# Will this change to a Trainium2 kernel pass its check?

The kernel runs 3 model parts in a row (ast, owsm, falcon3) on the 8 cores of one Trainium2 chip. It is written with Tile and Bass and kept as a source tree under src/, which a build step joins into one file. The check builds it, runs it in the instruction-level simulator with the race detector on, and compares the outputs with a reference. The source before the change passes.

## The change

~~~diff
--- a/src/ast/enter.py
+++ b/src/ast/enter.py
@@ -5,6 +5,8 @@
 BANK = 2
 def clear(k):
     k.pool.wait_ge(k.s.const, 3)
+    k.pool.memset(k.t.k[:], 0.0).then_inc(k.s.const, 1)
+    k.pool.wait_ge(k.s.const, 4)
     for layer in range(cfg.LAYERS):
         mem = k.pool.memset(getattr(k.t, f"a{layer}_o")[64:128, 1::2, :], 0.0)
     mem.then_inc(k.s.const, 1)
--- a/src/ast/layer.py
+++ b/src/ast/layer.py
@@ -6,30 +6,37 @@
 def wait_loads(k, engine, layer, first, count):
     for i in range(cfg.FIRST_LOAD + cfg.LOADS * layer + first, cfg.FIRST_LOAD + cfg.LOADS * layer + first + count):
         engine.wait_ge(k.s.ring[i % RING], 16 * (i // RING + 1))
-def fold_qkv(k, layer, pid):
+def _qkv(k, layer):
     t = k.t
+    at, g = cfg.bias_col(layer, 0), cfg.G_A + 6 * layer
+    return getattr(t, f"a{layer}_qkv"), t.vec0[:, g:g + 6], t.vec0[:, cfg.B_Q + layer:cfg.ROWS:2], t.bias[:, at:at + 3]
+def _up(k, layer):
+    t = k.t
+    at, g, own = cfg.bias_col(layer, 3), cfg.G_M + 6 * layer, cfg.B_UP + 3 * layer
+    return getattr(t, f"a{layer}_up"), t.vec0[:, g:g + 6], t.vec0[:, own:own + 3], t.bias[:, at:at + 3]
+def fold_products(k, layer, banks):
+    t = k.t
+    k.pe.wait_ge(k.s.pick, layer + 1)
+    b = cfg.B_A + 6 * layer
+    fold.products(k, _qkv(k, layer)[0], cfg.TILES, 3, t.vec0b[:, b:b + 6], banks[0])
+    wait_loads(k, k.pe, layer, cfg.UP, 1)
+    b = cfg.B_M + 6 * layer
+    fold.products(k, _up(k, layer)[0], cfg.TILES, 3, t.vec0b[:, b:b + 6], banks[1])
+def fold_finish(k, layer, banks):
+    for i, what in enumerate((_qkv, _up)):
+        w, gain, own, out = what(k, layer)
+        fold.finish(k, w, cfg.TILES, 3, gain, own, out, banks[i], 2 * layer + i)
+def pick(k, layer, pid):
     wait_loads(k, k.dve, layer, cfg.QKV, 3)
     enter.pick(k, layer, pid)
-    k.pe.wait_ge(k.s.pick, layer + 1)
-    at = cfg.bias_col(layer, 0)
-    a, b = cfg.G_A + 6 * layer, cfg.B_A + 6 * layer
-    fold.fold(k, getattr(t, f"a{layer}_qkv"), cfg.TILES, 3, t.vec0[:, a:a + 6], t.vec0b[:, b:b + 6],
-              t.vec0[:, cfg.B_Q + layer:cfg.ROWS:2], t.bias[:, at:at + 3], (3, 5)[layer], 2 * layer)
-def fold_up(k, layer):
-    t = k.t
-    wait_loads(k, k.pe, layer, cfg.UP, 1)
-    at = cfg.bias_col(layer, 3)
-    g, b, own = cfg.G_M + 6 * layer, cfg.B_M + 6 * layer, cfg.B_UP + 3 * layer
-    fold.fold(k, getattr(t, f"a{layer}_up"), cfg.TILES, 3, t.vec0[:, g:g + 6], t.vec0b[:, b:b + 6],
-              t.vec0[:, own:own + 3], t.bias[:, at:at + 3], (3, 5)[layer], 2 * layer + 1)
 def center(k, layer, c, half):
     at = 4 * layer + 2 * half + c + 1
-    norm.center(k, c, cfg.TILES, (4, 5)[c] if half == 0 else (6, 1)[c], 14 * layer + 7 * half, at, at, (0, 2)[half])
+    norm.center(k, c, cfg.TILES, (4, 5)[c] if half == 0 else (6, 1)[c], 14 * layer + 7 * half, at, at)
 def scale(k, layer, c, half):
     t = k.t
     e = cfg.EXCHANGES * layer + 4 * half + c
     norm.scale(k, c, cfg.TILES, (4, 5)[c] if half == 0 else (6, 1)[c], 14 * layer + 7 * half, t.eps[:, 0:1],
-               (t.an0, t.an1)[c], (t.ag0, t.ag1)[c], e, e - 4 if e >= 4 else None, (0, 2)[half])
+               (t.an0, t.an1)[c], (t.ag0, t.ag1)[c], e, e - 4 if e >= 4 else None)
 def carry(k, layer, half):
     at = (cfg.B_O, cfg.B_DOWN)[half] + 6 * layer
     for c in range(2):
@@ -43,33 +50,33 @@
     elif layer == 0:
         k.pe.wait_ge(s.fin, 3)
     project.project(k, c, getattr(t, f"a{layer}_qkv"), (t.ag0, t.ag1)[c], cfg.TILES, ((6, 7, 0), (1, 2, 3))[c], t.bias[:, at:at + 3],
-                    cfg.EXCHANGES * layer + c, 6 * layer, 4 * layer)
+                    cfg.EXCHANGES * layer + c, 6 * layer, 6 * layer)
 def attend(k, layer):
     t, s = k.t, k.s
     e = cfg.EXCHANGES * layer
     at = cfg.bias_col(layer, 2)
-    project.turn_v(k, 4, 4 * layer, layer)
+    project.turn_v(k, 4, 6 * layer, layer)
     mixes = (t.mixs0, t.mixs1)
     def send(c):
         mix = mixes[c][:].rearrange("p (s t) -> p s t", s=8)
         exchange.scatter(k, e + 2 + c, (t.mixg0, t.mixg1)[c][:], mix, "R p S t -> S p R t")
     for i in (2, 3, 6, 7):
         k.act.wait_ge(s.sent[i], 16 * layer)
-    attention.attention(k, t.bias[:, at:at + 1], 10 * layer, 2 * layer + 2, 4 * layer + 4, layer + 1,
+    attention.attention(k, t.bias[:, at:at + 1], 10 * layer, 2 * layer + 2, 6 * layer + 6, layer + 1,
                         lambda i: mixes[i // 3][:, i % 3 * 128:i % 3 * 128 + 128], {3: lambda: send(0), 5: lambda: send(1)},
-                        lambda step: None)
+                        lambda step: warm.warm(k, 7, 4 if step == 1 else 1))
 def mix_out(k, layer, c, tiles):
     t, s = k.t, k.s
     got, width = (t.mixg0, t.mixg1)[c], (48, 32)[c]
     mm = local.product(k, getattr(t, f"a{layer}_o"), got, 8, tiles, width, (7, 0)[c])
     if cfg.TILES - 1 in tiles:
         mm.then_inc(s.acc, 1)
-def between(k, layer):
+def between(k, layer, before, beside):
     s = k.s
     e = cfg.EXCHANGES * layer
     wait_loads(k, k.pe, layer, cfg.O_EVEN, 2)
-    warm.warm(k, 2, 8)
     k.pe.wait_ge(s.mix, 5 * layer + 5)
+    before()
     k.pe.wait_ge(s.arr[e + 2], 16)
     mix_out(k, layer, 0, range(0, 6))
     residual.add(k, 0, cfg.TILES, 7, 4 * layer + 1, 4 * layer + 1)
@@ -80,6 +87,7 @@
     mix_out(k, layer, 1, range(3, 6))
     residual.add(k, 1, cfg.TILES, 0, 4 * layer + 2, 4 * layer + 2)
     center(k, layer, 1, 1)
+    beside()
     scale(k, layer, 1, 1)
     carry(k, layer, 1)
     k.act.preload_act_table(AF.Gelu_apprx_tanh)
@@ -105,7 +113,7 @@
 def close_chunk(k, layer, c):
     mlp.sums(k, c, cfg.TILES, (2, 3)[c], cfg.EXCHANGES * layer + 6 + c)
     residual.add(k, c, cfg.TILES, (2, 3)[c], 4 * layer + 3 + c, 4 * layer + 3 + c)
-def layer(k, n, pid, late, ahead):
+def layer(k, n, late, before, beside, ahead):
     k.pe.wait_ge(k.s.da, 6 * n)
     k.pe.wait_ge(k.s.dd, 6 * n)
     for c in range(2):
@@ -115,13 +123,10 @@
         scale(k, n, c, 0)
     late()
     carry(k, n, 0)
-    if n == 0:
-        fold_qkv(k, 0, pid)
-        fold_up(k, 0)
     for c in range(2):
         project_chunk(k, n, c)
     attend(k, n)
-    between(k, n)
+    between(k, n, before, beside)
     ahead()
     for c in range(2):
         feed_chunk(k, n, c)
--- a/src/common/arena.py
+++ b/src/common/arena.py
@@ -31,7 +31,6 @@
     "ag0": (GATHER, [8, 6, 48], BF16),
     "ag1": (GATHER + 6144, [8, 6, 32], BF16),
     "q": (WORK, [640], BF16),
-    "k": (WORK + 1280, [640], BF16),
     "v": (WORK + 2560, [5, 128], BF16),
     "p": (WORK + 3840, [3, 640], BF16),
     "pt": (WORK + 7680, [3, 640], BF16),
@@ -44,6 +43,7 @@
     "hid": (WORK, [3, 640], BF16),
     "psrc0": (WORK + 3840, [8, 384], BF16),
     "psrc1": (WORK + 9984, [8, 256], BF16),
+    "k": (BRANCH + 20480, [2, 640], BF16),
     "vt": (INBOX, [640], BF16),
     "pdst0": (INBOX, [8, 384], BF16),
     "pdst1": (INBOX + 6144, [8, 256], BF16),
@@ -88,8 +88,8 @@
     "f_src": (BRANCH + 12512, [16, 96], BF16),
     "f_dst": (BRANCH + 15584, [2, 8, 96], BF16),
     "f_fin": (BRANCH + 18656, [2, 96], BF16),
-    "f_row": (BRANCH + 19040, [2, 128], BF16),
-    "f_all": (BRANCH + 19552, [8, 2, 128], BF16),
+    "f_row": (BRANCH + 23040, [2, 128], BF16),
+    "f_all": (BRANCH + 23552, [8, 2, 128], BF16),
     "f_gu0": (W_AST + 22528, [7, 2048], BF16),
     "f_gu1": (W_OWSM, [2, 2048], BF16),
     "f_gu2": (W_OWSM + 26624, [3, 2048], BF16),
--- a/src/common/attention.py
+++ b/src/common/attention.py
@@ -4,12 +4,11 @@
 HALF = 320
 def _scores(k, u, u0, posb):
     t, s = k.t, k.s
-    h = slice(u % 2 * 64, u % 2 * 64 + 64)
-    i = u // 2
+    h, i = u % 2, u // 2
     if u >= 2:
         k.pe.wait_ge(s.m if posb else s.p, u0 + u - 1)
     for half in range(2):
-        mm = k.pe.matmul(t.ps[:, u % 2 * 2 + half, 0:HALF], t.q[h, i * 128:(i + 1) * 128], t.k[h, half * HALF:(half + 1) * HALF],
+        mm = k.pe.matmul(t.ps[:, u % 2 * 2 + half, 0:HALF], t.q[:, i * 128:(i + 1) * 128], t.k[:, h, half * HALF:(half + 1) * HALF],
                          start=True, stop=True)
     mm.then_inc(s.s, 1)
 def _maximum(k, u, u0, posb):
--- a/src/common/fold.py
+++ b/src/common/fold.py
@@ -1,14 +1,13 @@
 from src.common.kit import OP
-def fold(k, w, tiles, parts, gain, bias, own, out, bank, i):
-    s, ps = k.s, k.t.ps
-    if i:
-        k.pe.wait_ge(s.fin, 2 * i - 1)
+def products(k, w, tiles, parts, bias, bank):
     for j in range(parts):
         for f in range(tiles):
-            mm = k.pe.matmul(ps[:, bank, j:j + 1], w[:, f, j * 128:(j + 1) * 128], bias[:, f:f + 1], start=f == 0, stop=f == tiles - 1)
-    mm.then_inc(s.fold, 1)
+            mm = k.pe.matmul(k.t.ps[:, bank, j:j + 1], w[:, f, j * 128:(j + 1) * 128], bias[:, f:f + 1], start=f == 0, stop=f == tiles - 1)
+    mm.then_inc(k.s.fold, 1)
+def finish(k, w, tiles, parts, gain, own, out, bank, i):
+    s = k.s
     k.dve.wait_ge(s.fold, i + 1)
-    k.dve.tensor_tensor(out, ps[:, bank, 0:parts], own, OP.add).then_inc(s.fin, 1)
+    k.dve.tensor_tensor(out, k.t.ps[:, bank, 0:parts], own, OP.add).then_inc(s.fin, 1)
     for f in range(tiles):
         mul = k.dve.tensor_scalar(w[:, f, :], w[:, f, :], gain[:, f:f + 1], None, OP.mult)
     mul.then_inc(s.fin, 1)
--- a/src/common/norm.py
+++ b/src/common/norm.py
@@ -1,7 +1,7 @@
-from src.common import exchange, warm
+from src.common import exchange
 from src.common.kit import AF, OP, WIDTH, bcast, own
 STEPS = 7
-def center(k, c, tiles, bank, n0, x0, r0, spare, src=None):
+def center(k, c, tiles, bank, n0, x0, r0, src=None):
     t, s = k.t, k.s
     w = WIDTH[c]
     total = t.ps[:, bank, 0:w]
@@ -10,7 +10,6 @@
     for f in range(tiles):
         mm = k.pe.matmul(total, t.ones[:], xb[:, f, :], start=f == 0, stop=f == tiles - 1)
     mm.then_inc(s.norm[c], 1)
-    warm.warm(k, spare, 3)
     k.dve.wait_ge(s.res, r0)
     k.dve.wait_ge(s.norm[c], n0 + 1)
     k.dve.scalar_tensor_tensor(d, bcast(total, 1, tiles), -1.0 / (tiles * 128), x, OP.mult, OP.add).then_inc(s.norm[c], 1)
@@ -20,7 +19,7 @@
     x, old = (own(a[:, 0:tiles, :], c) for a in (k.t.x, src or k.t.x))
     k.pool.wait_ge(k.s.norm[c], n0 + 2)
     k.pool.tensor_tensor(x, old, bcast(bias, 2, WIDTH[c]), OP.add).then_inc(k.s.bres, 1)
-def scale(k, c, tiles, bank, n0, eps, n, g, e, before, spare):
+def scale(k, c, tiles, bank, n0, eps, n, g, e, before):
     t, s = k.t, k.s
     w = WIDTH[c]
     total = t.ps[:, bank, 64:64 + w]
@@ -30,7 +29,6 @@
     for f in range(tiles):
         mm = k.pe.matmul(total, t.ones[:], sq[:, f, :], start=f == 0, stop=f == tiles - 1)
     mm.then_inc(s.norm[c], 1)
-    warm.warm(k, spare, 3)
     k.act.wait_ge(s.norm[c], n0 + 4)
     k.act.activation(log, total, AF.Ln, bias=eps, scale=1.0 / (tiles * 128)).then_inc(s.norm[c], 1)
     k.act.wait_ge(s.norm[c], n0 + 5)
--- a/src/common/project.py
+++ b/src/common/project.py
@@ -15,13 +15,15 @@
         q, got = t.q[:].rearrange("p (r t) -> p r t", t=OWN)[:, :, lo:lo + WIDTH[c]], blocks(got[:, ::-1], c)
     k.dve.tensor_scalar(q, got, bias[:, 0:1], 0.125, OP.add, OP.mult).then_inc(s.qin, 1)
     k.act.wait_ge(s.prj, j0 + 3 * c + 2)
-    k.act.activation(spread(t.k[:], c), blocks(t.ps[:, banks[1], 0:COLS[c]], c), AF.Identity, bias=bias[:, 1:2]).then_inc(s.kin, 1)
+    for h in range(2):
+        half = slice(64 * h, 64 * h + 64)
+        k.act.activation(spread(t.k[half, h, :], c), blocks(t.ps[half, banks[1], 0:COLS[c]], c), AF.Identity, bias=bias[half, 1:2]).then_inc(s.kin, 1)
     k.act.wait_ge(s.prj, j0 + 3 * c + 3)
     k.act.activation(spread(t.vt[:], c), blocks(t.ps[:, banks[2], 0:COLS[c]], c), AF.Copy).then_inc(s.kin, 1)
 def turn_v(k, bank, k0, v0):
     t, s = k.t, k.s
     ps = half_words(t, bank)[:, 0:640]
-    k.pe.wait_ge(s.kin, k0 + 4)
+    k.pe.wait_ge(s.kin, k0 + 6)
     for i in range(5):
         mm = k.pe.transpose(ps[:, i * 128:(i + 1) * 128], t.vt[:, i * 128:(i + 1) * 128], t.ident[:])
     mm.then_inc(s.vturn, 1)
--- a/src/owsm/config.py
+++ b/src/owsm/config.py
@@ -12,7 +12,7 @@
 ACC = BRES = 8
 NORM0 = 28
 FOLDS = 4
-PRJ, QIN, KIN, VIN = 12, 4, 8, 2
+PRJ, QIN, KIN, VIN = 12, 4, 12, 2
 UNITS = 20
 UP, DOWN = 12, 24
 
--- a/src/owsm/layer.py
+++ b/src/owsm/layer.py
@@ -16,8 +16,8 @@
 def first_norm(k, c):
     t = k.t
     k.dve.wait_ge(k.s.sent[5], 32)
-    norm.center(k, c, cfg.TILES, (4, 5)[c], cfg.NORM0, 9 + c, 8, 7, t.xb)
-    norm.scale(k, c, cfg.TILES, (4, 5)[c], cfg.NORM0, t.eps[:, 0:1], (t.on0, t.on1)[c], (t.og0, t.og1)[c], cfg.NORM + c, 12 + c, 7)
+    norm.center(k, c, cfg.TILES, (4, 5)[c], cfg.NORM0, 9 + c, 8, t.xb)
+    norm.scale(k, c, cfg.TILES, (4, 5)[c], cfg.NORM0, t.eps[:, 0:1], (t.on0, t.on1)[c], (t.og0, t.og1)[c], cfg.NORM + c, 12 + c)
 def projections(k):
     t, s = k.t, k.s
     for c in range(2):
@@ -49,7 +49,7 @@
             conv.merge_conv(k, 1, 1, 7, 1, ((s.wa, 1),))
     wait_loads(k, k.dve, cfg.POS, 2)
     bias = t.bias[:, cfg.QKV_BIAS + 2:cfg.QKV_BIAS + 3]
-    attention.attention(k, bias, cfg.UNITS, cfg.QIN + 2, cfg.KIN + 4, cfg.VIN + 1,
+    attention.attention(k, bias, cfg.UNITS, cfg.QIN + 2, cfg.KIN + 6, cfg.VIN + 1,
                         lambda i: t.mixs[:, 513 - 128 * i:641 - 128 * i], {5: lambda: att.send(k)}, lambda step: None, t.hank, beside)
 def merge_branches(k):
     t, s = k.t, k.s
@@ -67,8 +67,8 @@
 def second_norm(k, c):
     t = k.t
     merge.add(k, c, cfg.ACC + 1, cfg.BRES + 2)
-    norm.center(k, c, cfg.TILES, (6, 7)[c], cfg.NORM0 + 7, cfg.XB + 1 + c, cfg.RES + 1 + c, 4)
-    norm.scale(k, c, cfg.TILES, (6, 7)[c], cfg.NORM0 + 7, t.eps[:, 0:1], (t.on0, t.on1)[c], (t.og0, t.og1)[c], cfg.NORM_M + c, cfg.NORM + c, 4)
+    norm.center(k, c, cfg.TILES, (6, 7)[c], cfg.NORM0 + 7, cfg.XB + 1 + c, cfg.RES + 1 + c)
+    norm.scale(k, c, cfg.TILES, (6, 7)[c], cfg.NORM0 + 7, t.eps[:, 0:1], (t.on0, t.on1)[c], (t.og0, t.og1)[c], cfg.NORM_M + c, cfg.NORM + c)
 def feed_chunk(k, c):
     t, s = k.t, k.s
     if c == 0:
@@ -110,12 +110,13 @@
 def rest(k):
     t, s = k.t, k.s
     merge_branches(k)
+    setup.fold_products(k, 6, 3)
     for c in range(2):
         second_norm(k, c)
     for c in range(2):
         norm.carry(k, c, cfg.TILES, cfg.NORM0 + 7, t.vec1[:, cfg.B_MDOWN:cfg.B_MDOWN + 8])
     k.act.preload_act_table(AF.Silu)
-    setup.fold_weights(k, 6, 2)
+    setup.fold_finish(k, 6, 3)
     k.pe.wait_ge(s.fin, 13)
     warm.warm(k, 2, 8)
     feed_chunk(k, 0)
--- a/src/owsm/setup.py
+++ b/src/owsm/setup.py
@@ -19,16 +19,21 @@
     for i, at in enumerate((cfg.B_O, cfg.B_O, cfg.B_OUT, cfg.B_OUT)):
         op = k.dve.tensor_scalar(t.bmask[:, i, :], t.vec1[:, at:at + 8], t.edge[:, i % 2:i % 2 + 1], None, OP.mult)
     op.then_inc(k.s.dg, 1)
-def fold_weights(k, which, bank):
+def _parts(k, which):
     t = k.t
-    w, parts, gain, bias, own, out, first, count = {
+    return {
         4: (t.o_qkv, 3, cfg.G_A, cfg.B_A, cfg.B_Q, cfg.QKV_BIAS, cfg.QKV, 3),
         5: (t.o_in, 2, cfg.G_G, cfg.B_G, cfg.B_IN, cfg.IN_BIAS, cfg.IN, 1),
         6: (t.o_mup, 2, cfg.G_M, cfg.B_M, cfg.B_MUP, cfg.MUP_BIAS, cfg.MUP, 1),
     }[which]
+def fold_products(k, which, bank):
+    w, parts, _, bias, _, _, first, count = _parts(k, which)
     wait_loads(k, k.pe, first, count)
-    fold.fold(k, w, cfg.TILES, parts, t.vec1[:, gain:gain + 8], t.vec1b[:, bias:bias + 8], t.vec1[:, own:own + parts],
-              t.bias[:, out:out + parts], bank, which)
+    fold.products(k, w, cfg.TILES, parts, k.t.vec1b[:, bias:bias + 8], bank)
+def fold_finish(k, which, bank):
+    t = k.t
+    w, parts, gain, _, own, out, _, _ = _parts(k, which)
+    fold.finish(k, w, cfg.TILES, parts, t.vec1[:, gain:gain + 8], t.vec1[:, own:own + parts], t.bias[:, out:out + parts], bank, which)
 def diagonals(k):
     t = k.t
     for i in range(40):
--- a/src/schedule.py
+++ b/src/schedule.py
@@ -21,23 +21,27 @@
     k.y0 = nc.dram_tensor("y0_all", [640, 768], BF16)
     k.y1 = nc.dram_tensor("y1_all", [640, 1024], BF16)
     return k
-def prepare_second(k, pid):
-    ast_layer.fold_qkv(k, 1, pid)
-    ast_layer.fold_up(k, 1)
+def columns_of_owsm(k):
+    setup.columns(k, 4, ast_cfg.ROW_LOADS + owsm_cfg.ROW_LOADS, 3)
+def products_of_owsm(k):
+    setup.fold_products(k, 4, 4)
+    setup.fold_products(k, 5, 5)
 def prepare_owsm(k):
-    setup.columns(k, 5, ast_cfg.ROW_LOADS + owsm_cfg.ROW_LOADS, 3)
     setup.masks(k)
-    for i in (4, 5):
-        setup.fold_weights(k, i, 5)
+    setup.fold_finish(k, 4, 4)
+    setup.fold_finish(k, 5, 5)
     setup.diagonals(k)
 def end_section(k, i):
     for engine in (k.pe, k.act, k.dve, k.pool):
         engine.drain().then_inc(k.s.end[i], 1)
-def first_columns(k):
+def first_weights(k, pid):
+    ast_layer.pick(k, 0, pid)
     k.pe.wait_ge(k.s.rows, 16 * ast_cfg.ROW_LOADS)
     vectors.to_columns(k, k.t.rows0, ast_cfg.ROWS, 3, k.t.vec0, k.t.vec0b, 0)
     for engine in (k.pe, k.dve, k.pool):
         engine.wait_ge(k.s.vec, 3)
+    ast_layer.fold_products(k, 0, (3, 1))
+    ast_layer.fold_finish(k, 0, (3, 1))
 def start(k, pid, pid_dve):
     s = k.s
     stream.issue_rows(k, k.act, ast_plan.rows(k, pid))
@@ -46,9 +50,10 @@
     ast_enter.clear(k)
     ast_enter.enter(k)
     for engine in (k.pe, k.act, k.dve, k.pool):
-        engine.wait_ge(s.const, 4)
-    ast_layer.layer(k, 0, pid_dve, lambda: first_columns(k), lambda: prepare_second(k, pid_dve))
-    ast_layer.layer(k, 1, pid_dve, lambda: None, lambda: prepare_owsm(k))
+        engine.wait_ge(s.const, 5)
+    ast_layer.layer(k, 0, lambda: first_weights(k, pid_dve), lambda: ast_layer.pick(k, 1, pid_dve),
+                    lambda: ast_layer.fold_products(k, 1, (4, 5)), lambda: ast_layer.fold_finish(k, 1, (4, 5)))
+    ast_layer.layer(k, 1, lambda: None, lambda: columns_of_owsm(k), lambda: products_of_owsm(k), lambda: prepare_owsm(k))
     owsm_layer.begin(k)
 def gates(k):
     s = k.s
@@ -92,9 +97,9 @@
         every(*small, *heads, *own, *mlp, "vec*", "edge", "bmask", "rows*", "an*", "ag*", "mixs0", "mixs1", "mixg0", "mixg1", "xrow", "stage",
               "yrow", "a0_*", "a1_*", "on*", "og*", "mixs", "bsrc", "diag", "hank", "o_qkv", "o_in", "o_mup", "o_mdown", "o_out", "o_o"),
         every(*small, *heads, "edge", "bmask", "vec2", "yrow", "og*", "mixs", "mixg", "bsrc", "bdst", "cg", "gu", "gated", "pair", "gstat", "sb", "wpair",
-              "hank", "diag", "mdiag", "o_qkv", "o_in", "o_out", "o_merge", "f_gu0") + [k.y0[:, :]],
+              "hank", "diag", "mdiag", "o_qkv", "o_in", "o_out", "o_merge", "f_gu0", "f_gu1") + [k.y0[:, :]],
         every(*small, *own, *mlp, "vec1b", "edge", "bmask", "on*", "og*", "mixg", "pair", "wpair", "mdiag", "o_o", "o_merge", "o_mup", "o_mdown",
-              "f_gu1", "f_gu2", "f_gu3", "f_part", "f_got", "f_tile", "f_y"),
+              "f_gu2", "f_gu3", "f_part", "f_got", "f_tile", "f_y"),
         every("ident", "ones", "vec2", "eps", "ps", "x", "xb", "pdst*", "yrow", "f_y", "f_h", "f_sq", "f_log", "f_rms", "f_gate", "f_act", "f_up", "f_hid",
               "f_gu*", "f_down") + [k.y1[:, :]],
         every("ident", "ps", "f_hid", "f_down", "f_tile", "f_src", "f_dst", "f_fin", "f_row", "f_all"),
--- a/src/traffic.py
+++ b/src/traffic.py
@@ -21,15 +21,16 @@
     sp, s = k.sp, k.s
     loads = owsm_plan.loads(k)
     sp.wait_ge(s.arr[18], 16)
-    nxt = stream.issue(k, loads[10:11], nxt)
+    nxt = stream.issue(k, loads[10:12], nxt)
     sp.wait_ge(s.arr[20], 16)
-    nxt = stream.issue(k, loads[11:12] + f3_plan.gate_up(k, 0, 7), nxt)
+    sp.wait_ge(s.prj, 18)
+    nxt = stream.issue(k, f3_plan.gate_up(k, 0, 9), nxt)
     sp.wait_ge(s.arr[16], 16)
     return nxt
 def rest(k, nxt):
     sp, s = k.sp, k.s
     sp.wait_ge(s.arr[21], 16)
-    nxt = stream.issue(k, f3_plan.gate_up(k, 7, 12), nxt)
+    nxt = stream.issue(k, f3_plan.gate_up(k, 9, 12), nxt)
     sp.wait_ge(s.arr[24], 16)
     return stream.issue(k, f3_plan.gate_up(k, 12, 16), nxt)
 def gates(k, nxt):
~~~

## Review

The change gives tile k a place in the BRANCH region at offset 20480 with 2 by 640 elements. What other tiles of src/common/arena.py lie in those bytes, and what do the region constants equal?

~~~text
$ cat -n src/common/arena.py | sed -n '1,80p'
1	from types import SimpleNamespace
2	from src.common.kit import BF16, F32
3	SMALL, OWN_AT, GATHER, WORK, INBOX, BRANCH, W_AST, W_OWSM, SIZE = 0, 4608, 13568, 23808, 38016, 48256, 76128, 128352, 212608
4	PLACES = {
5	    "ident": (0, [128], BF16),
6	    "ones": (256, [128], BF16),
7	    "vec0": (512, [84], F32),
8	    "vec0b": (864, [84], BF16),
9	    "vec1": (1056, [104], F32),
10	    "vec1b": (1472, [104], BF16),
11	    "vec2": (1696, [104], F32),
12	    "bias": (2112, [32], F32),
13	    "edge": (2240, [4], F32),
14	    "eps": (2272, [2], F32),
15	    "rows0": (2304, [128], BF16),
16	    "rows1": (2560, [128], BF16),
17	    "rows2": (2816, [128], BF16),
18	    "nmax": (3072, [4], F32),
19	    "rsum": (3104, [4], F32),
20	    "rinv": (3136, [4], F32),
21	    "lnv": (3168, [88], F32),
22	    "rstd": (3520, [88], F32),
23	    "mixq": (3872, [2, 128], BF16),
24	    "bmask": (4384, [4, 8], F32),
25	    "x": (OWN_AT, [8, 80], F32),
26	    "c": (OWN_AT + 2560, [8, 80], F32),
27	    "sq": (OWN_AT + 5120, [8, 80], BF16),
28	    "xb": (OWN_AT + 6400, [8, 80], BF16),
29	    "an0": (OWN_AT + 7680, [6, 48], BF16),
30	    "an1": (OWN_AT + 8256, [6, 32], BF16),
31	    "ag0": (GATHER, [8, 6, 48], BF16),
32	    "ag1": (GATHER + 6144, [8, 6, 32], BF16),
33	    "q": (WORK, [640], BF16),
34	    "k": (WORK + 1280, [640], BF16),
35	    "v": (WORK + 2560, [5, 128], BF16),
36	    "p": (WORK + 3840, [3, 640], BF16),
37	    "pt": (WORK + 7680, [3, 640], BF16),
38	    "mixs0": (WORK + 11520, [384], BF16),
39	    "mixs1": (WORK + 12288, [256], BF16),
40	    "mixg0": (WORK + 12864, [8, 48], BF16),
41	    "mixg1": (WORK + 13632, [8, 32], BF16),
42	    "mixs": (WORK + 11520, [642], BF16),
43	    "mixg": (WORK + 12864, [8, 82], BF16),
44	    "hid": (WORK, [3, 640], BF16),
45	    "psrc0": (WORK + 3840, [8, 384], BF16),
46	    "psrc1": (WORK + 9984, [8, 256], BF16),
47	    "vt": (INBOX, [640], BF16),
48	    "pdst0": (INBOX, [8, 384], BF16),
49	    "pdst1": (INBOX + 6144, [8, 256], BF16),
50	    "xrow": (BRANCH, [768], BF16),
51	    "stage": (BRANCH + 1536, [6, 3, 192], BF16),
52	    "yrow": (BRANCH + 10464, [1024], BF16),
53	    "on0": (OWN_AT + 7680, [8, 48], BF16),
54	    "on1": (OWN_AT + 8448, [8, 32], BF16),
55	    "og0": (GATHER, [8, 8, 48], BF16),
56	    "og1": (GATHER + 6144, [8, 8, 32], BF16),
57	    "cg": (INBOX + 1280, [8, 86], F32),
58	    "gu": (INBOX + 4032, [8, 86], BF16),
59	    "gated": (INBOX + 5408, [8, 82], BF16),
60	    "pair": (INBOX + 6720, [16, 82], BF16),
61	    "gstat": (INBOX + 9344, [2, 86], F32),
62	    "sb": (BRANCH, [2, 640], F32),
63	    "bsrc": (BRANCH + 5120, [2, 646], BF16),
64	    "bdst": (BRANCH + 7712, [8, 2, 86], BF16),
65	    "hank": (BRANCH + 12512, [2, 1152], BF16),
66	    "wpair": (BRANCH + 25312, [16, 80], BF16),
67	    "diag": (W_AST, [40, 128], BF16),
68	    "mdiag": (W_AST + 10240, [48, 128], BF16),
69	    "o_qkv": (W_OWSM, [8, 384], BF16),
70	    "o_in": (W_OWSM + 6144, [8, 256], BF16),
71	    "o_o": (W_OWSM + 10240, [8, 1024], BF16),
72	    "o_out": (W_OWSM + 26624, [8, 1024], BF16),
73	    "o_merge": (W_OWSM + 43008, [16, 1024], BF16),
74	    "o_mup": (W_OWSM + 75776, [8, 256], BF16),
75	    "o_mdown": (W_OWSM + 79872, [2, 1024], BF16),
76	    "f_part": (BRANCH, [8, 96], BF16),
77	    "f_got": (BRANCH + 1536, [8, 96], BF16),
78	    "f_tile": (BRANCH + 3072, [96], BF16),
79	    "f_y": (GATHER, [8, 96], BF16),
80	    "f_h": (GATHER + 1536, [16, 96], BF16),
~~~

Line 34 of src/common/arena.py still has the old k at WORK + 1280; the diff puts the new k at BRANCH bytes 20480 to 23040, which by lines 65 and 66 is past hank (12512 to 17120) and below wpair (from 25312). Which tiles do lines 80 to 119 add to the BRANCH, WORK and W_AST regions?

~~~text
$ cat -n src/common/arena.py | sed -n '80,119p'
80	    "f_h": (GATHER + 1536, [16, 96], BF16),
81	    "f_sq": (GATHER + 4608, [8, 96], BF16),
82	    "f_log": (GATHER + 6144, [96], F32),
83	    "f_rms": (GATHER + 6528, [96], F32),
84	    "f_gate": (BRANCH + 3264, [2, 192], F32),
85	    "f_act": (BRANCH + 4800, [2, 192], F32),
86	    "f_up": (BRANCH + 6336, [2, 192], F32),
87	    "f_hid": (BRANCH + 7872, [8, 96], BF16),
88	    "f_src": (BRANCH + 12512, [16, 96], BF16),
89	    "f_dst": (BRANCH + 15584, [2, 8, 96], BF16),
90	    "f_fin": (BRANCH + 18656, [2, 96], BF16),
91	    "f_row": (BRANCH + 19040, [2, 128], BF16),
92	    "f_all": (BRANCH + 19552, [8, 2, 128], BF16),
93	    "f_gu0": (W_AST + 22528, [7, 2048], BF16),
94	    "f_gu1": (W_OWSM, [2, 2048], BF16),
95	    "f_gu2": (W_OWSM + 26624, [3, 2048], BF16),
96	    "f_gu3": (W_OWSM + 10240, [4, 2048], BF16),
97	    "f_down": (W_OWSM + 43008, [8, 2048], BF16),
98	    "a0_qkv": (W_AST, [6, 384], BF16),
99	    "a0_o": (W_AST + 4608, [8, 768], BF16),
100	    "a0_up": (W_AST + 16896, [6, 384], BF16),
101	    "a0_down": (W_AST + 21504, [3, 768], BF16),
102	    "a1_qkv": (W_AST + 26112, [6, 384], BF16),
103	    "a1_o": (W_AST + 30720, [8, 768], BF16),
104	    "a1_up": (W_AST + 43008, [6, 384], BF16),
105	    "a1_down": (W_AST + 47616, [3, 768], BF16),
106	}
107	def place(nc):
108	    nc.alloc_sbuf_tensor("slab", [128, SIZE // 2], BF16)
109	    start = nc.sbuf_base - SIZE
110	    t = SimpleNamespace()
111	    for name, (offset, shape, dtype) in PLACES.items():
112	        setattr(t, name, nc.alloc_sbuf_tensor_at(name, [128, *shape], dtype, offset=start + offset))
113	    t.ps = nc.alloc_psum_tensor("banks", [128, 8, 512], F32)
114	    return t
115	def half_words(t, bank):
116	    return t.ps[:, bank, :].bitcast(BF16)
117	def touched(t, *names):
118	    hit = lambda name: any(name == x or x.endswith("*") and name.startswith(x[:-1]) for x in names)
119	    return [x[:] for name, x in vars(t).items() if hit(name)]
~~~

Lines 88 to 97 show f_all and f_row of BRANCH and f_gu1 at W_OWSM over o_qkv and the head of o_in; nothing else printed lies at 20480 to 23040 apart from the old f_all place, which the change moves. Hazards so far: f_gu1 overwriting o_qkv or o_in, banks of the folds. Which banks do center, scale and project of src/ast/layer.py use in the old source?

~~~text
$ cat -n src/ast/layer.py | sed -n '1,70p'
1	from src.ast import config as cfg
2	from src.ast import enter
3	from src.common import attention, exchange, fold, local, mlp, norm, project, residual, warm
4	from src.common.kit import AF, EXP_SET
5	from src.common.stream import RING
6	def wait_loads(k, engine, layer, first, count):
7	    for i in range(cfg.FIRST_LOAD + cfg.LOADS * layer + first, cfg.FIRST_LOAD + cfg.LOADS * layer + first + count):
8	        engine.wait_ge(k.s.ring[i % RING], 16 * (i // RING + 1))
9	def fold_qkv(k, layer, pid):
10	    t = k.t
11	    wait_loads(k, k.dve, layer, cfg.QKV, 3)
12	    enter.pick(k, layer, pid)
13	    k.pe.wait_ge(k.s.pick, layer + 1)
14	    at = cfg.bias_col(layer, 0)
15	    a, b = cfg.G_A + 6 * layer, cfg.B_A + 6 * layer
16	    fold.fold(k, getattr(t, f"a{layer}_qkv"), cfg.TILES, 3, t.vec0[:, a:a + 6], t.vec0b[:, b:b + 6],
17	              t.vec0[:, cfg.B_Q + layer:cfg.ROWS:2], t.bias[:, at:at + 3], (3, 5)[layer], 2 * layer)
18	def fold_up(k, layer):
19	    t = k.t
20	    wait_loads(k, k.pe, layer, cfg.UP, 1)
21	    at = cfg.bias_col(layer, 3)
22	    g, b, own = cfg.G_M + 6 * layer, cfg.B_M + 6 * layer, cfg.B_UP + 3 * layer
23	    fold.fold(k, getattr(t, f"a{layer}_up"), cfg.TILES, 3, t.vec0[:, g:g + 6], t.vec0b[:, b:b + 6],
24	              t.vec0[:, own:own + 3], t.bias[:, at:at + 3], (3, 5)[layer], 2 * layer + 1)
25	def center(k, layer, c, half):
26	    at = 4 * layer + 2 * half + c + 1
27	    norm.center(k, c, cfg.TILES, (4, 5)[c] if half == 0 else (6, 1)[c], 14 * layer + 7 * half, at, at, (0, 2)[half])
28	def scale(k, layer, c, half):
29	    t = k.t
30	    e = cfg.EXCHANGES * layer + 4 * half + c
31	    norm.scale(k, c, cfg.TILES, (4, 5)[c] if half == 0 else (6, 1)[c], 14 * layer + 7 * half, t.eps[:, 0:1],
32	               (t.an0, t.an1)[c], (t.ag0, t.ag1)[c], e, e - 4 if e >= 4 else None, (0, 2)[half])
33	def carry(k, layer, half):
34	    at = (cfg.B_O, cfg.B_DOWN)[half] + 6 * layer
35	    for c in range(2):
36	        norm.carry(k, c, cfg.TILES, 14 * layer + 7 * half, k.t.vec0[:, at:at + 6])
37	def project_chunk(k, layer, c):
38	    t, s = k.t, k.s
39	    at = cfg.bias_col(layer, 0)
40	    if c == 0:
41	        k.pe.wait_ge(s.fin, 4 * layer + 2)
42	        warm.warm(k, 6, 6)
43	    elif layer == 0:
44	        k.pe.wait_ge(s.fin, 3)
45	    project.project(k, c, getattr(t, f"a{layer}_qkv"), (t.ag0, t.ag1)[c], cfg.TILES, ((6, 7, 0), (1, 2, 3))[c], t.bias[:, at:at + 3],
46	                    cfg.EXCHANGES * layer + c, 6 * layer, 4 * layer)
47	def attend(k, layer):
48	    t, s = k.t, k.s
49	    e = cfg.EXCHANGES * layer
50	    at = cfg.bias_col(layer, 2)
51	    project.turn_v(k, 4, 4 * layer, layer)
52	    mixes = (t.mixs0, t.mixs1)
53	    def send(c):
54	        mix = mixes[c][:].rearrange("p (s t) -> p s t", s=8)
55	        exchange.scatter(k, e + 2 + c, (t.mixg0, t.mixg1)[c][:], mix, "R p S t -> S p R t")
56	    for i in (2, 3, 6, 7):
57	        k.act.wait_ge(s.sent[i], 16 * layer)
58	    attention.attention(k, t.bias[:, at:at + 1], 10 * layer, 2 * layer + 2, 4 * layer + 4, layer + 1,
59	                        lambda i: mixes[i // 3][:, i % 3 * 128:i % 3 * 128 + 128], {3: lambda: send(0), 5: lambda: send(1)},
60	                        lambda step: None)
61	def mix_out(k, layer, c, tiles):
62	    t, s = k.t, k.s
63	    got, width = (t.mixg0, t.mixg1)[c], (48, 32)[c]
64	    mm = local.product(k, getattr(t, f"a{layer}_o"), got, 8, tiles, width, (7, 0)[c])
65	    if cfg.TILES - 1 in tiles:
66	        mm.then_inc(s.acc, 1)
67	def between(k, layer):
68	    s = k.s
69	    e = cfg.EXCHANGES * layer
70	    wait_loads(k, k.pe, layer, cfg.O_EVEN, 2)
~~~

The remaining part of src/ast/layer.py holds between, feed and the chunk steps. Which banks and waits stand there around the new before, beside and ahead steps?

~~~text
$ cat -n src/ast/layer.py | sed -n '70,127p'
70	    wait_loads(k, k.pe, layer, cfg.O_EVEN, 2)
71	    warm.warm(k, 2, 8)
72	    k.pe.wait_ge(s.mix, 5 * layer + 5)
73	    k.pe.wait_ge(s.arr[e + 2], 16)
74	    mix_out(k, layer, 0, range(0, 6))
75	    residual.add(k, 0, cfg.TILES, 7, 4 * layer + 1, 4 * layer + 1)
76	    center(k, layer, 0, 1)
77	    k.pe.wait_ge(s.arr[e + 3], 16)
78	    mix_out(k, layer, 1, range(0, 3))
79	    scale(k, layer, 0, 1)
80	    mix_out(k, layer, 1, range(3, 6))
81	    residual.add(k, 1, cfg.TILES, 0, 4 * layer + 2, 4 * layer + 2)
82	    center(k, layer, 1, 1)
83	    scale(k, layer, 1, 1)
84	    carry(k, layer, 1)
85	    k.act.preload_act_table(AF.Gelu_apprx_tanh)
86	def feed_chunk(k, layer, c):
87	    t, s = k.t, k.s
88	    at = cfg.bias_col(layer, 3)
89	    if c == 0:
90	        k.pe.wait_ge(s.fin, 4 * layer + 4)
91	        warm.warm(k, 2, 6)
92	    mlp.up(k, c, getattr(t, f"a{layer}_up"), (t.ag0, t.ag1)[c], cfg.TILES, cfg.HIDDEN, AF.Gelu_apprx_tanh, t.bias[:, at:at + 3],
93	           cfg.EXCHANGES * layer + 4 + c, 6 * layer + 3 * c)
94	    if c == 0:
95	        wait_loads(k, k.pe, layer, cfg.DOWN, 1)
96	        k.pe.wait_ge(s.norm[1], 14 * layer + 14)
97	        k.pe.wait_ge(s.fin, (7, 11)[layer])
98	        for engine in (k.act, k.dve):
99	            engine.wait_ge(s.sent[2], 16 * layer + 16)
100	            engine.wait_ge(s.sent[3], 16 * layer + 16)
101	    else:
102	        k.act.preload_act_table_set(EXP_SET)
103	    mlp.down(k, c, getattr(t, f"a{layer}_down"), cfg.TILES, cfg.HIDDEN, 6 * layer + 3 * c + 3, 12 * layer)
104	    mlp.send(k, c, cfg.TILES, 12 * layer, cfg.EXCHANGES * layer + 6 + c)
105	def close_chunk(k, layer, c):
106	    mlp.sums(k, c, cfg.TILES, (2, 3)[c], cfg.EXCHANGES * layer + 6 + c)
107	    residual.add(k, c, cfg.TILES, (2, 3)[c], 4 * layer + 3 + c, 4 * layer + 3 + c)
108	def layer(k, n, pid, late, ahead):
109	    k.pe.wait_ge(k.s.da, 6 * n)
110	    k.pe.wait_ge(k.s.dd, 6 * n)
111	    for c in range(2):
112	        if n:
113	            close_chunk(k, n - 1, c)
114	        center(k, n, c, 0)
115	        scale(k, n, c, 0)
116	    late()
117	    carry(k, n, 0)
118	    if n == 0:
119	        fold_qkv(k, 0, pid)
120	        fold_up(k, 0)
121	    for c in range(2):
122	        project_chunk(k, n, c)
123	    attend(k, n)
124	    between(k, n)
125	    ahead()
126	    for c in range(2):
127	        feed_chunk(k, n, c)
~~~

Lines 37 to 46 and 90 to 97 gate the fold banks by fin counts, and the new products of layer 1 go to banks 4 and 5 between center and scale. The feed step waits on fin 7 or 11 only after mlp.up, so the banks of up decide whether a fold bank may be overwritten before its read. Which banks do up, down and sums of src/common/mlp.py use?

~~~text
$ cat -n src/common/mlp.py | sed -n '1,50p'
1	from src.common import exchange
2	from src.common.kit import AF, COLS, FIRST, WIDTH, blocks
3	UP = (2, 3, 4)
4	RING = (5, 6, 7, 0, 1)
5	def up(k, c, w, g, tiles, hidden, func, bias, e, u0):
6	    t, s = k.t, k.s
7	    k.pe.wait_ge(s.arr[e], 16)
8	    for h in range(hidden):
9	        for f in range(tiles):
10	            mm = k.pe.matmul(t.ps[:, UP[h], 0:COLS[c]], w[:, f, h * 128:(h + 1) * 128], g[:, :, f, :], start=f == 0, stop=f == tiles - 1)
11	        mm.then_inc(s.up, 1)
12	    for h in range(hidden):
13	        k.act.wait_ge(s.up, u0 + h + 1)
14	        k.act.activation(t.hid[:, h, FIRST[c]:FIRST[c] + COLS[c]], t.ps[:, UP[h], 0:COLS[c]], func, bias=bias[:, h:h + 1]).then_inc(s.act, 1)
15	def down(k, c, w, tiles, hidden, a0, d0):
16	    t, s = k.t, k.s
17	    width = tiles * WIDTH[c]
18	    src = (t.psrc0, t.psrc1)[c][:, :, 0:width]
19	    k.pe.wait_ge(s.act, a0)
20	    for f in range(tiles):
21	        d = c * tiles + f
22	        bank = RING[d % 5]
23	        if d >= 5:
24	            k.pe.wait_ge(s.dd if (d - 5) % 2 else s.da, d0 // 2 + (d - 5) // 2 + 1)
25	        for h in range(hidden):
26	            mm = k.pe.matmul(t.ps[:, bank, 0:COLS[c]], w[:, h, f * 128:(f + 1) * 128], t.hid[:, h, FIRST[c]:FIRST[c] + COLS[c]],
27	                             start=h == 0, stop=h == hidden - 1)
28	        mm.then_inc(s.down, 1)
29	        out = src[:, :, f * WIDTH[c]:(f + 1) * WIDTH[c]]
30	        got = blocks(t.ps[:, bank, 0:COLS[c]], c)
31	        if d % 2:
32	            k.dve.wait_ge(s.down, d0 + d + 1)
33	            k.dve.tensor_copy(out=out, in_=got).then_inc(s.dd, 1)
34	        else:
35	            k.act.wait_ge(s.down, d0 + d + 1)
36	            k.act.activation(out, got, AF.Copy).then_inc(s.da, 1)
37	def send(k, c, tiles, d0, e):
38	    t, s = k.t, k.s
39	    width = tiles * WIDTH[c]
40	    d = (c + 1) * tiles
41	    k.pool.wait_ge(s.da, d0 // 2 + (d + 1) // 2)
42	    k.pool.wait_ge(s.dd, d0 // 2 + d // 2)
43	    exchange.scatter(k, e, (t.pdst0, t.pdst1)[c][:, :, 0:width], (t.psrc0, t.psrc1)[c][:, :, 0:width], "R p S c -> S p R c")
44	def sums(k, c, tiles, bank, e):
45	    t, s = k.t, k.s
46	    width = tiles * WIDTH[c]
47	    k.pe.wait_ge(s.arr[e], 16)
48	    for r in range(8):
49	        mm = k.pe.matmul(t.ps[:, bank, 0:width], t.ident[:], (t.pdst0, t.pdst1)[c][:, r, 0:width], start=r == 0, stop=r == 7)
50	    mm.then_inc(s.acc, 1)
~~~

UP in src/common/mlp.py line 3 names banks 2, 3 and 4, and up waits on arr before its products; bank 4 is now also the bank of the qkv fold of layer 1 and of fold 4. Which waits do center and scale of src/common/norm.py put on PE and DVE ahead of that?

~~~text
$ cat -n src/common/norm.py | sed -n '1,43p'
1	from src.common import exchange, warm
2	from src.common.kit import AF, OP, WIDTH, bcast, own
3	STEPS = 7
4	def center(k, c, tiles, bank, n0, x0, r0, spare, src=None):
5	    t, s = k.t, k.s
6	    w = WIDTH[c]
7	    total = t.ps[:, bank, 0:w]
8	    x, d, sq, xb = (own(a[:, 0:tiles, :], c) for a in (src or t.x, t.c, t.sq, t.xb))
9	    k.pe.wait_ge(s.xb, x0)
10	    for f in range(tiles):
11	        mm = k.pe.matmul(total, t.ones[:], xb[:, f, :], start=f == 0, stop=f == tiles - 1)
12	    mm.then_inc(s.norm[c], 1)
13	    warm.warm(k, spare, 3)
14	    k.dve.wait_ge(s.res, r0)
15	    k.dve.wait_ge(s.norm[c], n0 + 1)
16	    k.dve.scalar_tensor_tensor(d, bcast(total, 1, tiles), -1.0 / (tiles * 128), x, OP.mult, OP.add).then_inc(s.norm[c], 1)
17	    k.act.wait_ge(s.norm[c], n0 + 2)
18	    k.act.activation(sq, d, AF.Square).then_inc(s.norm[c], 1)
19	def carry(k, c, tiles, n0, bias, src=None):
20	    x, old = (own(a[:, 0:tiles, :], c) for a in (k.t.x, src or k.t.x))
21	    k.pool.wait_ge(k.s.norm[c], n0 + 2)
22	    k.pool.tensor_tensor(x, old, bcast(bias, 2, WIDTH[c]), OP.add).then_inc(k.s.bres, 1)
23	def scale(k, c, tiles, bank, n0, eps, n, g, e, before, spare):
24	    t, s = k.t, k.s
25	    w = WIDTH[c]
26	    total = t.ps[:, bank, 64:64 + w]
27	    d, sq = (own(a[:, 0:tiles, :], c) for a in (t.c, t.sq))
28	    log, rstd = t.lnv[:, c * 48:c * 48 + w], t.rstd[:, c * 48:c * 48 + w]
29	    k.pe.wait_ge(s.norm[c], n0 + 3)
30	    for f in range(tiles):
31	        mm = k.pe.matmul(total, t.ones[:], sq[:, f, :], start=f == 0, stop=f == tiles - 1)
32	    mm.then_inc(s.norm[c], 1)
33	    warm.warm(k, spare, 3)
34	    k.act.wait_ge(s.norm[c], n0 + 4)
35	    k.act.activation(log, total, AF.Ln, bias=eps, scale=1.0 / (tiles * 128)).then_inc(s.norm[c], 1)
36	    k.act.wait_ge(s.norm[c], n0 + 5)
37	    k.act.activation(rstd, log, AF.Exp, scale=-0.5).then_inc(s.norm[c], 1)
38	    k.dve.wait_ge(s.norm[c], n0 + 6)
39	    if before is not None:
40	        k.dve.wait_ge(s.sent[before % 8], 16 * (before // 8 + 1))
41	    k.dve.tensor_tensor(n[:], d, bcast(rstd, 1, tiles), OP.mult).then_inc(s.norm[c], 1)
42	    k.pool.wait_ge(s.norm[c], n0 + STEPS)
43	    exchange.gather(k, e, g[:].rearrange("p r f t -> p r (f t)"), n[:].rearrange("p f t -> p (f t)"), "R p c -> S p R c")
~~~

The norm functions give the DVE and PE order within center and scale. What are HIDDEN and TILES for the ast layers, so that the third hidden part truly lands in bank 4?

~~~text
$ grep -rnE . src/ast/config.py
1:LAYERS = 2
2:TILES = 6
3:HIDDEN = 3
4:EXCHANGES = 8
5:G_A, B_A, B_O, G_M, B_M, B_DOWN, B_UP, B_Q, ROWS = 0, 12, 24, 36, 48, 60, 72, 78, 84
6:ROW_LOADS = 13
7:QKV, UP, O_EVEN, O_ODD, DOWN, LOADS = 0, 3, 4, 5, 6, 7
8:FIRST_LOAD = 1
9:def bias_col(layer, part):
10:    return 6 * layer + part
~~~

The moved f_gu1 load waits for arr 20 and prj 18. Where do reads of o_qkv stand in src/owsm/layer.py?

~~~text
$ cat -n src/owsm/layer.py | sed -n '1,75p'
1	from src.common import attention, mlp, norm, outlet, project, residual, warm
2	from src.common.kit import AF, EXP_SET, OP, own
3	from src.falcon3 import enter as f3
4	from src.owsm import att, branch, conv, merge, setup
5	from src.owsm import config as cfg
6	from src.owsm.setup import wait_loads
7	def enter(k, c, bank, sums_exchange):
8	    t, s = k.t, k.s
9	    mlp.sums(k, c, 6, bank, sums_exchange)
10	    k.dve.wait_ge(s.bres, 7 + c)
11	    k.dve.wait_ge(s.acc, 7 + c)
12	    w = (48, 32)[c]
13	    got = t.ps[:, bank, 0:6 * w].rearrange("p (f t) -> p f t", t=w)
14	    k.dve.tensor_tensor(own(t.xb[:, 0:6, :], c), got, own(t.x[:, 0:6, :], c), OP.add)
15	    k.dve.tensor_tensor(own(t.xb[:, 6:8, :], c), got[:, 0:2, :], own(t.x[:, 0:2, :], c), OP.add).then_inc(s.xb, 1)
16	def first_norm(k, c):
17	    t = k.t
18	    k.dve.wait_ge(k.s.sent[5], 32)
19	    norm.center(k, c, cfg.TILES, (4, 5)[c], cfg.NORM0, 9 + c, 8, 7, t.xb)
20	    norm.scale(k, c, cfg.TILES, (4, 5)[c], cfg.NORM0, t.eps[:, 0:1], (t.on0, t.on1)[c], (t.og0, t.og1)[c], cfg.NORM + c, 12 + c, 7)
21	def projections(k):
22	    t, s = k.t, k.s
23	    for c in range(2):
24	        branch.inputs(k, c)
25	    k.act.preload_act_table_set(EXP_SET)
26	    branch.send(k)
27	    for c in range(2):
28	        if c:
29	            k.pe.wait_ge(s.gelu, 2)
30	        project.project(k, c, t.o_qkv, (t.og0, t.og1)[c], cfg.TILES, ((0, 1, 2), (5, 6, 7))[c], t.bias[:, cfg.QKV_BIAS:cfg.QKV_BIAS + 3],
31	                        cfg.NORM + c, cfg.PRJ, cfg.KIN, True)
32	def attend(k):
33	    t, s = k.t, k.s
34	    project.turn_v(k, 7, cfg.KIN, cfg.VIN)
35	    k.pe.wait_ge(s.gelu, 4)
36	    def beside(step):
37	        if step == 1:
38	            branch.center(k)
39	        if step == 2:
40	            branch.scale(k)
41	        if step in (5, 6):
42	            conv.convolve(k, step - 5)
43	        if step in (8, 9):
44	            wait_loads(k, k.pe, cfg.OUT, 1)
45	            conv.output(k, step - 8)
46	        if step == 11:
47	            conv.merge_conv(k, 1, 0, 7, 0, ((s.loc, 2), (s.dg, 3)))
48	        if step == 12:
49	            conv.merge_conv(k, 1, 1, 7, 1, ((s.wa, 1),))
50	    wait_loads(k, k.dve, cfg.POS, 2)
51	    bias = t.bias[:, cfg.QKV_BIAS + 2:cfg.QKV_BIAS + 3]
52	    attention.attention(k, bias, cfg.UNITS, cfg.QIN + 2, cfg.KIN + 4, cfg.VIN + 1,
53	                        lambda i: t.mixs[:, 513 - 128 * i:641 - 128 * i], {5: lambda: att.send(k)}, lambda step: None, t.hank, beside)
54	def merge_branches(k):
55	    t, s = k.t, k.s
56	    wait_loads(k, k.pe, cfg.MERGE, 2)
57	    k.pe.wait_ge(s.mix, cfg.UNITS // 2 + 5)
58	    k.pe.wait_ge(s.wa, 2)
59	    merge.product(k, 1)
60	    wait_loads(k, k.pe, cfg.O, 1)
61	    for r in range(2):
62	        att.output(k, r)
63	    for r in range(2):
64	        conv.merge_conv(k, 0, r, (4, 5)[r], 2 + r, ((s.att, r + 1),))
65	    k.pe.wait_ge(s.wa, 4)
66	    merge.product(k, 0)
67	def second_norm(k, c):
68	    t = k.t
69	    merge.add(k, c, cfg.ACC + 1, cfg.BRES + 2)
70	    norm.center(k, c, cfg.TILES, (6, 7)[c], cfg.NORM0 + 7, cfg.XB + 1 + c, cfg.RES + 1 + c, 4)
71	    norm.scale(k, c, cfg.TILES, (6, 7)[c], cfg.NORM0 + 7, t.eps[:, 0:1], (t.on0, t.on1)[c], (t.og0, t.og1)[c], cfg.NORM_M + c, cfg.NORM + c, 4)
72	def feed_chunk(k, c):
73	    t, s = k.t, k.s
74	    if c == 0:
75	        k.pe.wait_ge(s.fin, 14)
~~~

Which banks and reads of o_in does src/owsm/branch.py contain?

~~~text
$ grep -rnE . src/owsm/branch.py
1:from src.common import exchange
2:from src.common.kit import AF, COLS, OP, bcast, blocks, spread, windows
3:from src.owsm import config as cfg
4:BANK = 7
5:WIDE = 86
6:def inputs(k, c):
7:    t, s = k.t, k.s
8:    banks, g = ((6, 7), (3, 4))[c], (t.og0, t.og1)[c]
9:    k.pe.wait_ge(s.arr[cfg.NORM + c], 16)
10:    for j in range(2):
11:        for f in range(cfg.TILES):
12:            mm = k.pe.matmul(t.ps[:, banks[j], 0:COLS[c]], t.o_in[:, f, j * 128:(j + 1) * 128], g[:, :, f, :],
13:                             start=f == 0, stop=f == cfg.TILES - 1)
14:        mm.then_inc(s.gin, 1)
15:    for j in range(2):
16:        k.act.wait_ge(s.gin, 2 * c + j + 1)
17:        k.act.activation(spread(t.bsrc[:, j, 3:643], c), blocks(t.ps[:, banks[j], 0:COLS[c]], c), AF.Gelu_apprx_tanh,
18:                         bias=t.bias[:, cfg.IN_BIAS + j:cfg.IN_BIAS + j + 1]).then_inc(s.gelu, 1)
19:def send(k):
20:    t, s = k.t, k.s
21:    k.pool.wait_ge(s.pad, 1)
22:    k.pool.wait_ge(s.gelu, 4)
23:    for j in range(2):
24:        exchange.scatter(k, cfg.BRANCH + j, t.bdst[:, :, j, :], windows(t.bsrc[:, j, :], 80, WIDE), "R p S c -> S p R c")
25:def _gate(t):
26:    return t.bdst[:, 4:8, :, :].rearrange("p r j c -> p (r j) c")
27:def center(k):
28:    t, s = k.t, k.s
29:    total = t.ps[:, BANK, 0:WIDE]
30:    for j in range(2):
31:        k.pe.wait_ge(s.arr[cfg.BRANCH + j], 16)
32:    for f in range(8):
33:        mm = k.pe.matmul(total, t.ones[:], _gate(t)[:, f, :], start=f == 0, stop=f == 7)
34:    mm.then_inc(s.gs, 1)
35:    k.dve.wait_ge(s.gs, 1)
36:    k.dve.scalar_tensor_tensor(t.cg[:], bcast(total, 1, 8), -1.0 / 1024, _gate(t), OP.mult, OP.add).then_inc(s.gs, 1)
37:    k.act.wait_ge(s.gs, 2)
38:    k.act.activation(t.gu[:], t.cg[:], AF.Square).then_inc(s.gs, 1)
39:def scale(k):
40:    t, s = k.t, k.s
(59 lines in all)
~~~

o_in is read in branch.inputs ahead of project on PE, so prj 18 follows it. Which bank does att.output of src/owsm/att.py use, and who reads it before s.att rises?

~~~text
$ grep -rnE . src/owsm/att.py
1:from src.common import exchange, local
2:from src.common.kit import OP, bcast, windows
3:from src.owsm import config as cfg
4:WIDE = 82
5:BANKS = (2, 3)
6:def send(k):
7:    exchange.scatter(k, cfg.MIX, k.t.mixg[:], windows(k.t.mixs[:], 80, WIDE), "R p S t -> S p R t")
8:def output(k, r):
9:    t, s = k.t, k.s
10:    k.pe.wait_ge(s.arr[cfg.MIX], 16)
11:    local.product(k, t.o_o, t.mixg, 8, range(4 * r, 4 * r + 4), WIDE, BANKS[r], 4 * r).then_inc(s.at, 1)
12:    ps = t.ps[:, BANKS[r], 0:4 * WIDE].rearrange("p (f t) -> p f t", t=WIDE)
13:    out, own = t.pair[:, 4 * r:4 * r + 4, :], t.vec1[:, cfg.B_O + 4 * r:cfg.B_O + 4 * r + 4]
14:    k.dve.wait_ge(s.at, r + 1)
15:    k.dve.tensor_tensor(out[:, :, 1:81], ps[:, :, 1:81], bcast(own, 2, 80), OP.add)
16:    for i, col in enumerate((0, 81)):
17:        op = k.dve.scalar_tensor_tensor(out[:, :, col], ps[:, :, col], t.edge[:, i:i + 1], t.bmask[:, i, 4 * r:4 * r + 4], OP.mult, OP.add)
18:    op.then_inc(s.att, 1)
~~~

How does src/common/project.py use j0 and k0, and do the kin counts 6 for each section of project agree with the new base KIN of 12?

~~~text
$ cat -n src/common/project.py | sed -n '1,29p'
1	from src.common.arena import half_words
2	from src.common.kit import AF, AT, COLS, FIRST, OP, OWN, WIDTH, blocks, spread
3	def project(k, c, w, g, tiles, banks, bias, e, j0, k0, reverse=False):
4	    t, s = k.t, k.s
5	    k.pe.wait_ge(s.arr[e], 16)
6	    for part in range(3):
7	        for f in range(tiles):
8	            mm = k.pe.matmul(t.ps[:, banks[part], 0:COLS[c]], w[:, f, part * 128:(part + 1) * 128], g[:, :, f, :],
9	                             start=f == 0, stop=f == tiles - 1)
10	        mm.then_inc(s.prj, 1)
11	    k.dve.wait_ge(s.prj, j0 + 3 * c + 1)
12	    q, got = t.q[:, FIRST[c]:FIRST[c] + COLS[c]], t.ps[:, banks[0], 0:COLS[c]]
13	    if reverse:
14	        lo = OWN - AT[c] - WIDTH[c]
15	        q, got = t.q[:].rearrange("p (r t) -> p r t", t=OWN)[:, :, lo:lo + WIDTH[c]], blocks(got[:, ::-1], c)
16	    k.dve.tensor_scalar(q, got, bias[:, 0:1], 0.125, OP.add, OP.mult).then_inc(s.qin, 1)
17	    k.act.wait_ge(s.prj, j0 + 3 * c + 2)
18	    k.act.activation(spread(t.k[:], c), blocks(t.ps[:, banks[1], 0:COLS[c]], c), AF.Identity, bias=bias[:, 1:2]).then_inc(s.kin, 1)
19	    k.act.wait_ge(s.prj, j0 + 3 * c + 3)
20	    k.act.activation(spread(t.vt[:], c), blocks(t.ps[:, banks[2], 0:COLS[c]], c), AF.Copy).then_inc(s.kin, 1)
21	def turn_v(k, bank, k0, v0):
22	    t, s = k.t, k.s
23	    ps = half_words(t, bank)[:, 0:640]
24	    k.pe.wait_ge(s.kin, k0 + 4)
25	    for i in range(5):
26	        mm = k.pe.transpose(ps[:, i * 128:(i + 1) * 128], t.vt[:, i * 128:(i + 1) * 128], t.ident[:])
27	    mm.then_inc(s.vturn, 1)
28	    k.dve.wait_ge(s.vturn, v0 + 1)
29	    k.dve.tensor_copy(out=t.v[:].rearrange("p i f -> p (i f)"), in_=ps).then_inc(s.vin, 1)
~~~

Bank 4 in mlp.up against fold_finish stays open. What does the check of the changed kernel return?

## Verdict

1. The change moves k to BRANCH 20480 with zeroed halves, splits folds into products and finish, uses banks 4 and 5 for folds 2 to 5, and loads f_gu1 earlier.
2. k: 20480 to 23040 is clear of hank (ends 17120), f_fin (ends 19040) and the moved f_row (23040). Each project call raises kin three times per chunk, which matches the waits of 6 and KIN 12. Closed.
3. f_gu1 covers o_qkv and half of o_in. prj 18 follows branch.inputs and both project calls on PE. Closed.
4. Fold 6 in bank 3: PE has waited for s.att 2 (layer.py 64), and warm waits for fin 13. Closed.
5. Bank 4 weighs most. Before, folds 2 to 5 used bank 5, which mlp.down takes first, after fin 7 or 11. Now the first fold of each pair is in bank 4, and UP is (2, 3, 4) with HIDDEN 3. feed_chunk waits only for fin 4 (layer 1: 8) and arr of chunk 0 before up writes bank 4; the fin 7 or 11 wait stands after up. The DVE add that reads bank 4 raises fin to 5 (9), after scale of chunk 1. No line orders that read before the PE write, so it likely is reported as a race.

Forecast: data race.

## The check

~~~text
tile_stack_ast_owsm_falcon3.py: 36 modules, 1504 lines
E   concourse.bass_interp.WorkerRaceCondition: Worker process crashed during simulation: 1 (exit code 1), 2 (exit code 1), 3 (exit code 1), 5 (exit code 1), 6 (exit code 1), 7 (exit code 1), 8 (exit code 1)
E   Worker 1 raised bass_rust.PsumBankConflict: PSUM bank conflict (core 0): PE WRITE(banks) and the earlier DVE READ(banks) both use PSUM bank 4, partitions 0-31, and nothing orders them: the earlier instruction is DVE instruction #74 and engine PE is only synchronized with DVE instructions through #72. Two engines may not access one 2048-byte PSUM bank within the same 32-partition quadrant at the same time, reads included and whether or not their bytes overlap (here partitions 0-127 on DVE and 0-127 on PE): the bank is one single-ported RAM per partition and the hardware does not arbitrate. On trn2 the NEFF runs to completion and NRT reports TRAINIUM_NC_ERROR_TYPE_PSUM_COLLISION (NRT_EXEC_COMPLETED_WITH_ERR, code 1004), a colliding read can return corrupted data and a colliding Activation or DVE write is mostly dropped; measured for every pairing of a PE write, an Activation read or write and a DVE read or write in one block, clean across quadrants and across banks. Order the two with a semaphore wait, or put them on different banks. (neuron-cc's scheduler fences such pairs, in a p
E   Prior Instruction I-1040 : DVE TensorTensor wait:S[fold]>=3 out=[dt.float32@timed_kernel/bias_101_set+6:[[32, 128], [1, 3]]] in=[dt.float32@banks_set+2048:[[4096, 128], [1, 3]], dt.float32@timed_kernel/vec0_96_set+79:[[84, 128], [2, 3]]] op=AluOpType.add  update:S[fin]++1 layer=timed_kernel
E   Current Instruction I-1075 :  PE Matmult out=[dt.float32@banks_set+2048:[[4096, 128], [1, 384]]] in=[dt.bfloat16@timed_kernel/ag0_120_set:[[2304, 128], [288, 8], [1, 48]], dt.bfloat16@timed_kernel/a0_up_189_set+256:[[2304, 128], [1, 128]]] start_tensor_calc=True stop_tensor_calc=False tile_size=(128, 128) tile_position=(0, 0)  layer=timed_kernel
E   Prior READ AP: PhysicalAccessPattern(ap=[[4096, 128], [1, 3]], offset=2048, dtype=dt.float32, dynamic_ap_info=None, memref='banks', memsetref='banks_set', shape_register=None, bass_ap=None)
E   Current WRITE AP: PhysicalAccessPattern(ap=[[4096, 128], [1, 384]], offset=2048, dtype=dt.float32, dynamic_ap_info=None, memref='banks', memsetref='banks_set', shape_register=None, bass_ap=None)
E   Prior Instruction Traceback:
E     File "test_sim_stack_ast_owsm_falcon3.py", line 1161, in test_tile_stack_ast_owsm_falcon3
E       _rtest()
E     File "test_sim_stack_ast_owsm_falcon3.py", line 867, in test_tile_stack_ast_owsm_falcon3
E       _ret = tile_stack_ast_owsm_falcon3_kernel(tc, ins, outs)
E     File "src/main.py:8, in tile_stack_ast_owsm_falcon3_kernel
E       schedule__run(tc, ins, outs)
E     File "src/schedule.py:114, in schedule__run
E       schedule__start(k, pid, pid_dve)
E     File "src/schedule.py:54, in schedule__start
E       ast_layer__layer(k, 0, lambda: schedule__first_weights(k, pid_dve), lambda: ast_layer__pick(k, 1, pid_dve),
E     File "src/ast/layer.py:130, in ast_layer__layer
E       ahead()
E     File "src/schedule.py:55, in <lambda>
E       lambda: ast_layer__fold_products(k, 1, (4, 5)), lambda: ast_layer__fold_finish(k, 1, (4, 5)))
E     File "src/ast/layer.py:28, in ast_layer__fold_finish
E       common_fold__finish(k, w, ast_config__TILES, 3, gain, own, out, banks[i], 2 * layer + i)
E     File "src/common/fold.py:10, in common_fold__finish
E       k.dve.tensor_tensor(out, k.t.ps[:, bank, 0:parts], own, common_kit__OP.add).then_inc(s.fin, 1)
E   Current Instruction Traceback:
E     File "test_sim_stack_ast_owsm_falcon3.py", line 1161, in test_tile_stack_ast_owsm_falcon3
E       _rtest()
E     File "test_sim_stack_ast_owsm_falcon3.py", line 867, in test_tile_stack_ast_owsm_falcon3
E       _ret = tile_stack_ast_owsm_falcon3_kernel(tc, ins, outs)
E     File "src/main.py:8, in tile_stack_ast_owsm_falcon3_kernel
E       schedule__run(tc, ins, outs)
E     File "src/schedule.py:114, in schedule__run
E       schedule__start(k, pid, pid_dve)
E     File "src/schedule.py:54, in schedule__start
E       ast_layer__layer(k, 0, lambda: schedule__first_weights(k, pid_dve), lambda: ast_layer__pick(k, 1, pid_dve),
E     File "src/ast/layer.py:132, in ast_layer__layer
E       ast_layer__feed_chunk(k, n, c)
E     File "src/ast/layer.py:100, in ast_layer__feed_chunk
E       common_mlp__up(k, c, getattr(t, f"a{layer}_up"), (t.ag0, t.ag1)[c], ast_config__TILES, ast_config__HIDDEN, common_kit__AF.Gelu_apprx_tanh, t.bias[:, at:at + 3],
E     File "src/common/mlp.py:10, in common_mlp__up
E       mm = k.pe.matmul(t.ps[:, common_mlp__UP[h], 0:common_kit__COLS[c]], w[:, f, h * 128:(h + 1) * 128], g[:, :, f, :], start=f == 0, stop=f == tiles - 1)
E   (The other workers' errors are in this exception's `raised`, and on stderr.)
1 failed
~~~

## Finding the cause

The output shows the PE write of mlp.up in bank 4 with no order to the DVE add of fold_finish. Bank 7 is a candidate: mix_out of chunk 0 fills it. Does src/common/residual.py read it on DVE, and with which counts?

~~~text
$ cat -n src/common/residual.py | sed -n '1,9p'
1	from src.common.kit import OP, WIDTH, own
2	def add(k, c, tiles, bank, a0, b0):
3	    t, s = k.t, k.s
4	    x, xb = own(t.x[:, 0:tiles, :], c), own(t.xb[:, 0:tiles, :], c)
5	    k.dve.wait_ge(s.bres, b0)
6	    k.dve.wait_ge(s.acc, a0)
7	    got = t.ps[:, bank, 0:tiles * WIDTH[c]].rearrange("p (f t) -> p f t", t=WIDTH[c])
8	    k.dve.tensor_tensor(xb, got, x, OP.add).then_inc(s.xb, 1)
9	    k.dve.tensor_tensor(x, got, x, OP.add).then_inc(s.res, 1)
~~~

The residual lines decide whether bank 7 is read to the end before the products. Which lines of the changed src/schedule.py name the fold banks?

~~~text
$ grep -rnE 'fold_products|fold_finish|columns_of_owsm|setup\.columns' src/schedule.py
24:def columns_of_owsm(k):
25:    setup.columns(k, 4, ast_cfg.ROW_LOADS + owsm_cfg.ROW_LOADS, 3)
27:    setup.fold_products(k, 4, 4)
28:    setup.fold_products(k, 5, 5)
31:    setup.fold_finish(k, 4, 4)
32:    setup.fold_finish(k, 5, 5)
43:    ast_layer.fold_products(k, 0, (3, 1))
44:    ast_layer.fold_finish(k, 0, (3, 1))
55:                    lambda: ast_layer.fold_products(k, 1, (4, 5)), lambda: ast_layer.fold_finish(k, 1, (4, 5)))
56:    ast_layer.layer(k, 1, lambda: None, lambda: columns_of_owsm(k), lambda: products_of_owsm(k), lambda: prepare_owsm(k))
~~~

Which functions of src/ name bank 7 or t.ps bank constants, so that a reader of bank 7 between mix_out and the down step is not missed?

~~~text
$ grep -rnE '\b7\b|BANKS? =|RING = |half_words\(' src
src/traffic.py:10:    nxt = stream.issue(k, first[4:7], nxt)
src/traffic.py:14:    nxt = stream.issue(k, second[6:7] + owsm[0:4], nxt)
src/common/norm.py:3:STEPS = 7
src/common/arena.py:93:    "f_gu0": (W_AST + 22528, [7, 2048], BF16),
src/common/arena.py:115:def half_words(t, bank):
src/common/stream.py:1:RING = 12
src/common/mlp.py:4:RING = (5, 6, 7, 0, 1)
src/common/mlp.py:49:        mm = k.pe.matmul(t.ps[:, bank, 0:width], t.ident[:], (t.pdst0, t.pdst1)[c][:, r, 0:width], start=r == 0, stop=r == 7)
src/common/project.py:25:    ps = half_words(t, bank)[:, 0:640]
src/common/outlet.py:6:    ps = half_words(t, bank)[0:OWN, 0:tiles * 128]
src/common/vectors.py:5:    ps = half_words(t, bank)[:, 0:count]
src/common/attention.py:41:        mm = k.pe.transpose(half_words(t, 4 + u % 2)[:, j * 128:(j + 1) * 128], t.p[:, u % 3, j * 128:(j + 1) * 128], t.ident[:])
src/common/attention.py:45:    src = half_words(t, 4 + u % 2)[:, 0:640]
src/common/attention.py:73:    k.pe.transpose(half_words(t, 6)[:, 0:128], t.mixq[:, i % 2, :], t.ident[:]).then_inc(s.tt, 1)
src/common/attention.py:76:    got = half_words(k.t, 6)[:, 0:128]
src/owsm/att.py:5:BANKS = (2, 3)
src/owsm/config.py:9:QKV, IN, POS, MUP, MDOWN, OUT, O, MERGE, LOADS = 0, 3, 4, 6, 7, 8, 9, 10, 12
src/owsm/layer.py:10:    k.dve.wait_ge(s.bres, 7 + c)
src/owsm/layer.py:11:    k.dve.wait_ge(s.acc, 7 + c)
src/owsm/layer.py:30:        project.project(k, c, t.o_qkv, (t.og0, t.og1)[c], cfg.TILES, ((0, 1, 2), (5, 6, 7))[c], t.bias[:, cfg.QKV_BIAS:cfg.QKV_BIAS + 3],
src/owsm/layer.py:34:    project.turn_v(k, 7, cfg.KIN, cfg.VIN)
src/owsm/layer.py:47:            conv.merge_conv(k, 1, 0, 7, 0, ((s.loc, 2), (s.dg, 3)))
src/owsm/layer.py:49:            conv.merge_conv(k, 1, 1, 7, 1, ((s.wa, 1),))
src/owsm/layer.py:70:    norm.center(k, c, cfg.TILES, (6, 7)[c], cfg.NORM0 + 7, cfg.XB + 1 + c, cfg.RES + 1 + c)
src/owsm/layer.py:71:    norm.scale(k, c, cfg.TILES, (6, 7)[c], cfg.NORM0 + 7, t.eps[:, 0:1], (t.on0, t.on1)[c], (t.og0, t.og1)[c], cfg.NORM_M + c, cfg.NORM + c)
src/owsm/layer.py:117:        norm.carry(k, c, cfg.TILES, cfg.NORM0 + 7, t.vec1[:, cfg.B_MDOWN:cfg.B_MDOWN + 8])
src/owsm/layer.py:133:    outlet.rows(k, cfg.TILES, 7, cfg.XB + 4, 2, 1)
src/owsm/setup.py:50:    pool.wait_ge(s.sent[7], 32)
src/owsm/merge.py:2:BANKS = (0, 1)
src/owsm/merge.py:10:                                 start=half == 1 and f == 0 and i == 8, stop=half == 0 and i == 7, skip_group_check=True)
src/owsm/plan.py:23:    flags = k.nc.inline_tensor(np.array([[c != 0, c != 7, c == 6, c == 7] for c in range(8)], np.float32), name="core_flags")
src/owsm/conv.py:4:BANK = 7
src/owsm/branch.py:4:BANK = 7
src/owsm/branch.py:8:    banks, g = ((6, 7), (3, 4))[c], (t.og0, t.og1)[c]
src/owsm/branch.py:33:        mm = k.pe.matmul(total, t.ones[:], _gate(t)[:, f, :], start=f == 0, stop=f == 7)
src/owsm/branch.py:44:        mm = k.pe.matmul(total, t.ones[:], t.gu[:, f, :], start=f == 0, stop=f == 7)
src/owsm/branch.py:52:    k.pool.wait_ge(s.gs, 7)
src/ast/config.py:7:QKV, UP, O_EVEN, O_ODD, DOWN, LOADS = 0, 3, 4, 5, 6, 7
src/ast/layer.py:34:    norm.center(k, c, cfg.TILES, (4, 5)[c] if half == 0 else (6, 1)[c], 14 * layer + 7 * half, at, at)
src/ast/layer.py:38:    norm.scale(k, c, cfg.TILES, (4, 5)[c] if half == 0 else (6, 1)[c], 14 * layer + 7 * half, t.eps[:, 0:1],
(61 lines in all)
~~~

The bank search shows down as a user of bank 7 through RING, and residual.add reads bank 7 on DVE before center of chunk 0. Lines 27, 31 and 55 of src/schedule.py set bank 4 for folds 2 and 4. Does the kernel pass with the first fold of each pair in bank 7?

The message names PSUM bank 4: the DVE TensorTensor waiting for fold 3, which is the add of fold.finish (fold.py line 10) for fold 2, and the PE matmul of mlp.up (mlp.py line 10). The change put fold 2 in bank 4 (schedule.py line 55) and fold 4 as well (lines 27 and 31), where all of folds 2 to 5 used bank 5 before. UP is (2, 3, 4), so the third hidden part of up writes bank 4. PE waits ahead of up for fin 4 or 8 and for arr of chunk 0, while the add raises fin to 5 or 9; fin 7 or 11 is awaited after up. Bank 7 is read by residual.add of chunk 0 before its center, which PE has awaited through norm in scale, and is next written by down after fin 7 or 11.

~~~diff
--- a/src/schedule.py
+++ b/src/schedule.py
@@ -24,11 +24,11 @@
 def columns_of_owsm(k):
     setup.columns(k, 4, ast_cfg.ROW_LOADS + owsm_cfg.ROW_LOADS, 3)
 def products_of_owsm(k):
-    setup.fold_products(k, 4, 4)
+    setup.fold_products(k, 4, 7)
     setup.fold_products(k, 5, 5)
 def prepare_owsm(k):
     setup.masks(k)
-    setup.fold_finish(k, 4, 4)
+    setup.fold_finish(k, 4, 7)
     setup.fold_finish(k, 5, 5)
     setup.diagonals(k)
 def end_section(k, i):
@@ -52,7 +52,7 @@
     for engine in (k.pe, k.act, k.dve, k.pool):
         engine.wait_ge(s.const, 5)
     ast_layer.layer(k, 0, lambda: first_weights(k, pid_dve), lambda: ast_layer.pick(k, 1, pid_dve),
-                    lambda: ast_layer.fold_products(k, 1, (4, 5)), lambda: ast_layer.fold_finish(k, 1, (4, 5)))
+                    lambda: ast_layer.fold_products(k, 1, (7, 5)), lambda: ast_layer.fold_finish(k, 1, (7, 5)))
     ast_layer.layer(k, 1, lambda: None, lambda: columns_of_owsm(k), lambda: products_of_owsm(k), lambda: prepare_owsm(k))
     owsm_layer.begin(k)
 def gates(k):
~~~

The kernel is likely to pass: the add of folds 2 and 4 in bank 7 is awaited through fin 7 and 11 before down takes banks 5 and 7, and up keeps banks 2 to 4. The products stay ahead of scale, so the gain of the change likely remains.

~~~text
tile_stack_ast_owsm_falcon3.py: 36 modules, 1504 lines
Relative error of output 0 in the simulator: 4.131e-03
Relative error of output 1 in the simulator: 5.190e-03
Relative error of output 2 in the simulator: 6.160e-03
1 passed
~~~

The fix was run again with one part left out at a time (lines of the changed kernel):
- src/schedule.py:27: needed; without it: E   AssertionError: relative error 6.041572e-01 > 2e-2 in output 1
- src/schedule.py:31: needed; without it: E   concourse.bass_interp.WorkerRaceCondition: Worker process crashed during simulation: 1 (exit code 1), 2 (exit code 1), 3 (exit code 1), 4 (exit code 1), 5 (exit code 1), 6 (exit code 1), 7 (exit c
- src/schedule.py:55: needed; without it: E   concourse.bass_interp.WorkerRaceCondition: Worker process crashed during simulation: 2 (exit code 1), 3 (exit code 1), 7 (exit code 1), 8 (exit code 1)

## Why

The change put folds 2 and 4 in PSUM bank 4 (src/schedule.py), the third bank of UP in src/common/mlp.py. In layer 0, PE waits for fin 4 and arr of chunk 0 before mlp.up writes it, but the DVE add that reads fold 2 raises fin to 5; fin 7 is awaited after up. The first run reports PsumBankConflict between that add and a matmul of mlp.up. With folds 2 and 4 in bank 7 the check passed; without the patch's line 55 it crashed. Layer 1 repeats the pattern with fold 4 and fin 9; no run isolates it: without line 27 or 31, products and finish differ in bank. In these sources, folds held where the next PE write to their bank stood behind a fin wait covering the DVE add; fold 2 failed where it stood ahead.

Read before the verdict: src/common/arena.py:1-80, src/common/arena.py:80-119, src/ast/layer.py:1-70, src/ast/layer.py:70-127, src/common/mlp.py:1-50, src/common/norm.py:1-43, src/owsm/layer.py:1-75, src/common/project.py:1-29.
